# Will this change to a Trainium2 kernel pass its check?

The kernel runs 3 model parts in a row (bertl, mixerl, mpt1b) on the 8 cores of one Trainium2 chip. It is written with Tile and Bass and kept as a source tree under src/, which a build step joins into one file. The check builds it, runs it in the instruction-level simulator with the race detector on, and compares the outputs with a reference. The source before the change passes.

## The change

~~~diff
--- a/src/bertl/oproj.py
+++ b/src/bertl/oproj.py
@@ -32,6 +32,7 @@
     for h, acc in enumerate(halves):
         norm.normalize(k, n1[:, h * 512 : (h + 1) * 512], acc, mean, rstd)
     yield Step(v=3.9)
+    yield Need("columns_b")
     yield Need("mix1_sent")
     ps, tmp = flip(k, n1, N), k.buf("x1_tmp")
     nc.vector.tensor_tensor(out=tmp, in0=ps, in1=column(k["g_a"]), op=ALU.mult)
--- a/src/bertl/plan.py
+++ b/src/bertl/plan.py
@@ -44,8 +44,8 @@
     "hid_rest": Buf((128, 4, 4, 128), "norm", "chan"),
     "part_rest": Buf((128, 4, 1024), "norm", "p.up"),
     "rcv_rest0": Buf((128, 4, 1024), "ffn5", "p.up"),
-    "n2_first": Buf((96, 1024), "norm", "norm", F32),
-    "n2_rest": Buf((64, 1024), "mffn", "p.up", F32),
+    "n2_first": Buf((96, 1024), "norm", "norm"),
+    "n2_rest": Buf((64, 1024), "mffn", "p.up"),
     "y0_first": Buf((96, 1024), "norm", "end"),
     "y0_rest": Buf((64, 1024), "mffn", "end"),
     **{f"y0_all_first{n}": Buf((128, 2, 1024), "tok", "end") for n in range(3)},
--- a/src/bertl/qkv.py
+++ b/src/bertl/qkv.py
@@ -3,17 +3,20 @@
 from src.bertl.inputs import flip_tile
 from src.common.mm import chain_steps
 from src.common.tokens import SEG_TILES
-from src.common.weave import Done, Step
+from src.common.weave import Done, Need, Step
 ALU, ACT = mybir.AluOpType, mybir.ActivationFunctionType
 def lane(k):
     for seg in range(2):
         yield from queries_and_keys(k, seg)
-    for seg in range(2):
-        k.nc.gpsimd.memset(k.keep(f"vA{seg}", k.buf("vA", seg))[:, :, :, HEAD : HEAD + 1], 1.0)
-        yield from values(k, seg, 0, 4)
-        yield from values(k, seg, 4, 1)
-        yield Done(f"v{seg}", 0.2)
-    k["columns_b"].flip()
+def values_lane(k, seg):
+    yield Need(f"qk{seg}" if seg == 0 else "max1")
+    k.nc.gpsimd.memset(k.keep(f"vA{seg}", k.buf("vA", seg))[:, :, :, HEAD : HEAD + 1], 1.0)
+    yield from values(k, seg, 0, 4)
+    yield from values(k, seg, 4, 1)
+    yield Done(f"v{seg}", 0.2)
+    if seg == 1:
+        k["columns_b"].flip()
+        yield Done("columns_b")
 def queries_and_keys(k, seg):
     tiles = SEG_TILES[seg]
     for n in ("qT", "kT", "qA", "kA"):
--- a/src/bertl/scores.py
+++ b/src/bertl/scores.py
@@ -3,23 +3,22 @@
 from src.common.weave import Done, Need, Step
 ALU, AXIS = mybir.AluOpType, mybir.AxisListType
 HALF = SEG // 2
-def lane(k):
-    for seg in range(2):
-        yield Need(f"qk{seg}")
-        mx, mx1, negm = k.buf("mx", seg), k.buf("mx1", seg), k.buf("negm", seg)
+def lane(k, seg):
+    yield Need(f"qk{seg}")
+    mx, mx1, negm = k.buf("mx", seg), k.buf("mx1", seg), k.buf("negm", seg)
+    for t in range(5):
+        for r in range(2):
+            yield tile_max(k, seg, mx, t, r)
+    k.nc.vector.tensor_tensor(out=mx1, in0=mx[:, :, :, 0], in1=mx[:, :, :, 1], op=ALU.max)
+    k.nc.vector.tensor_scalar(out=negm, in0=mx1, scalar1=-1.0, scalar2=None, op0=ALU.mult)
+    yield Step(v=0.3)
+    for h in range(HEADS):
+        ps = k.banks.misc((128, SEG), mybir.dt.bfloat16)
         for t in range(5):
-            for r in range(2):
-                yield tile_max(k, seg, mx, t, r)
-        k.nc.vector.tensor_tensor(out=mx1, in0=mx[:, :, :, 0], in1=mx[:, :, :, 1], op=ALU.max)
-        k.nc.vector.tensor_scalar(out=negm, in0=mx1, scalar1=-1.0, scalar2=None, op0=ALU.mult)
-        yield Step(v=0.3)
-        for h in range(HEADS):
-            ps = k.banks.misc((128, SEG), mybir.dt.bfloat16)
-            for t in range(5):
-                k.nc.tensor.transpose(ps[HEAD : HEAD + 1, t * 128 : (t + 1) * 128], negm[:, t, h : h + 1], k.consts.eye)
-            k.nc.scalar.copy(out=k[f"qA{seg}"][HEAD : HEAD + 1, h, :], in_=ps[HEAD : HEAD + 1, :])
-            yield Step(pe=0.35, s=0.75, slack=0.7)
-        yield Done(f"max{seg}", 0.1)
+            k.nc.tensor.transpose(ps[HEAD : HEAD + 1, t * 128 : (t + 1) * 128], negm[:, t, h : h + 1], k.consts.eye)
+        k.nc.scalar.copy(out=k[f"qA{seg}"][HEAD : HEAD + 1, h, :], in_=ps[HEAD : HEAD + 1, :])
+        yield Step(pe=0.35, s=0.75, slack=0.7)
+    yield Done(f"max{seg}", 0.1)
 def tile_max(k, seg, mx, t, r):
     nc, qT, kT = k.nc, k[f"qT{seg}"], k[f"kT{seg}"]
     banks = [k.banks.single() for _ in range(HEADS)]
--- a/src/common/warm.py
+++ b/src/common/warm.py
@@ -1,6 +1,6 @@
-EVERY = 0.5
-MOST = 20
-SCORES, UNTIL = 20.0, 85.0
+EVERY = 0.45
+MOST = 8
+SCORES = 20.0
 class Warmer:
     def __init__(self, k):
         self.k, self.z = k, k.buf("zeros")
@@ -11,6 +11,6 @@
             for _ in range(n):
                 self.k.nc.tensor.matmul(ps, lhsT=self.z[:, :128], rhs=self.z, start=True, stop=True)
     def fill(self, a, z):
-        if SCORES < a and z < UNTIL:
+        if SCORES < a:
             self.emit(min(int((z - a) / EVERY), MOST), self.k.banks.misc)
 
--- a/src/mixerl/plan.py
+++ b/src/mixerl/plan.py
@@ -11,7 +11,7 @@
     "row_bcd": Buf((128, 1024), "load", Y),
     "b_c16": Buf((128, 8), "load", T),
     "b_fold": Buf((128, 4), "load", Y, F32),
-    "nt": Buf((ROWS, 1024), T, T, F32),
+    "nt": Buf((ROWS, 1024), T, T),
     "h_t": Buf((ROWS, 1024), T, C),
     "hx": Buf((ROWS, 8, 128), "ffn5", T),
     "uT": Buf((128, 4, 128), T, C),
--- a/src/schedule.py
+++ b/src/schedule.py
@@ -15,7 +15,7 @@
     yield from channel_ffn.finish(k, "crit")
     yield from pnorm.lane(k)
 def side_work(k):
-    yield Need("max1")
+    yield Need("columns_b")
     yield Idle("v")
     yield mloads.prepare(k)
     yield Idle("v")
@@ -48,8 +48,8 @@
         mloads.load_rest(k)
         Weaver(k.warmer).run([
             spine(k), tail(k), norm_m.rest(k), channel_ffn.finish(k, "rest"), outputs(k), mlp.finish(k),
-            oproj.lane(k, 0), softmax.lane(k), scores.lane(k), oproj.lane(k, 1), channel_ffn.lane(k, "crit"),
-            channel_norm.residual(k), side_work(k), pfold.lane(k), bffn.lane_first(k), qkv.lane(k), bffn.lane_rest(k),
-            channel_ffn.lane(k, "rest"), mlp.lane(k),
+            oproj.lane(k, 0), softmax.lane(k), scores.lane(k, 0), scores.lane(k, 1), oproj.lane(k, 1),
+            channel_ffn.lane(k, "crit"), channel_norm.residual(k), side_work(k), pfold.lane(k), bffn.lane_first(k),
+            qkv.lane(k), qkv.values_lane(k, 0), qkv.values_lane(k, 1), bffn.lane_rest(k), channel_ffn.lane(k, "rest"), mlp.lane(k),
         ])
 
~~~

## Review

The diff moves the flip of columns_b into values_lane and splits the score lane, so the places that set or use columns_b, Need names and the banks decide much. Which lines of src name columns_b, max0, max1, qk0, v0, v1, n2_first, n2_rest, nt or the Warmer?

~~~text
$ grep -rnE 'columns_b|max1|max\{|qk\{|"v[01]"|v\{seg\}|n2_|"nt"|[wW]armer|banks\.|mix1_sent' src
src/mpt1b/mlp.py:27:        ps, y2 = k.banks.single(), k.buf("y2", c)
src/mpt1b/fold.py:5:    yield Need("mix1_sent")
src/bertl/norm_m.py:6:    n2, y0 = k.buf(f"n2_{which}"), k.keep(f"y0_{which}", k.buf(f"y0_{which}"))
src/bertl/plan.py:47:    "n2_first": Buf((96, 1024), "norm", "norm", F32),
src/bertl/plan.py:48:    "n2_rest": Buf((64, 1024), "mffn", "p.up", F32),
src/bertl/scores.py:8:        yield Need(f"qk{seg}")
src/bertl/scores.py:17:            ps = k.banks.misc((128, SEG), mybir.dt.bfloat16)
src/bertl/scores.py:22:        yield Done(f"max{seg}", 0.1)
src/bertl/scores.py:25:    banks = [k.banks.single() for _ in range(HEADS)]
src/bertl/loads.py:18:    k.keep("columns_b", Columns(k, "b", vectors, nc.gpsimd))
src/bertl/softmax.py:9:        yield Need(f"max{seg}")
src/bertl/softmax.py:14:        yield Need(f"v{seg}")
src/bertl/softmax.py:22:    nc, qA, kA, ps = k.nc, k[f"qA{seg}"], k[f"kA{seg}"], k.banks.pair()
src/bertl/softmax.py:29:    ps, rsum = k.banks.misc((128, 3, HEADS, HEAD + 1)), k.turn("rsum")
src/bertl/qkv.py:15:        yield Done(f"v{seg}", 0.2)
src/bertl/qkv.py:16:    k["columns_b"].flip()
src/bertl/qkv.py:27:            k.warmer.emit(2)
src/bertl/qkv.py:37:    yield Done(f"qk{seg}", 0.2)
src/bertl/qkv.py:39:    ps, at, w = k.banks.misc(), seg * SEG + lo, k[f"w_{which}"]
src/bertl/qkv.py:51:    vA, ps = k[f"vA{seg}"], k.banks.misc((128, 4, 128))
src/bertl/oproj.py:15:        return [k.banks.single()[:N, :] for _ in range(2)]
src/bertl/oproj.py:16:    pair = k.banks.pair()
src/bertl/oproj.py:35:    yield Need("mix1_sent")
src/schedule.py:4:from src.common.warm import Warmer
src/schedule.py:18:    yield Need("max1")
src/schedule.py:42:        k.warmer = Warmer(k)
src/schedule.py:43:        k.warmer.emit(9)
src/schedule.py:49:        Weaver(k.warmer).run([
src/common/flip.py:4:    ps = k.banks.misc((128, blocks, rows), BF16)
src/common/warm.py:4:class Warmer:
src/common/warm.py:10:            ps = bank() if bank else self.k.banks.single()
src/common/warm.py:15:            self.emit(min(int((z - a) / EVERY), MOST), self.k.banks.misc)
src/common/reduce.py:4:        self.k, self.rows, self.left, self.ps = k, rows, left, k.banks.pair()
src/common/columns.py:15:        ps = k.banks.single((128, 1024), mybir.dt.bfloat16)
src/common/ffn.py:8:    ps = k.banks.single()
src/common/ffn.py:14:    ps = k.banks.pair()
src/common/ffn.py:23:    ps = k.banks.single()
src/mixerl/plan.py:14:    "nt": Buf((ROWS, 1024), T, T, F32),
src/mixerl/fold.py:9:    ps, total = k.banks.misc(), k.keep("b_fold", k.buf("b_fold"))
src/mixerl/loads.py:20:    ps = k.banks.misc((128, 6), mybir.dt.bfloat16)
(43 lines in all)
~~~

The grep showed columns_b kept in src/bertl/loads.py:18 and flipped in src/bertl/qkv.py:16, Need names in scores, softmax and schedule, and banks.misc, single and pair used widely. What does src/common/banks.py hold in full, as the change reorders users of the banks?

~~~text
$ grep -rnE '^' src/common/banks.py
1:from concourse import mybir
2:BF16, F32 = mybir.dt.bfloat16, mybir.dt.float32
3:PAIRS, SINGLES, REST = 2, 2, 2
4:class Banks:
5:    def __init__(self, k):
6:        pool = lambda name, bufs: k.stack.enter_context(k.tc.psum_pool(name=name, bufs=bufs))
7:        self.pairs, self.singles, self.rest = pool("pairs", PAIRS), pool("singles", SINGLES), pool("rest", REST)
8:    def pair(self):
9:        return self.pairs.tile([128, 2, 512], F32, tag="pair", name="pair")
10:    def single(self, shape=(128, 512), dtype=F32):
11:        return self.singles.tile(list(shape), dtype, tag="single", name="single")
12:    def misc(self, shape=(128, 512), dtype=F32):
13:        return self.rest.tile(list(shape), dtype, tag="misc", name="misc")
~~~

The first grep pointed to src/schedule.py:49, where the Weaver takes the lanes, and the diff imports Need from src.common.weave. How does the weaver choose the next lane, handle Need and Done, and call the Warmer's fill?

~~~text
$ cat -n src/common/weave.py | sed -n '1,80p'
1	from typing import NamedTuple
2	COLUMNS = 1900.0
3	TINY = 0.065
4	class Step(NamedTuple):
5	    pe: float = 0.0
6	    v: float = 0.0
7	    s: float = 0.0
8	    slack: float = 0.0
9	    lag: float = 0.0
10	class Need(NamedTuple):
11	    event: str
12	class Done(NamedTuple):
13	    event: str
14	    lag: float = 0.0
15	    net: float = 0.0
16	class Idle(NamedTuple):
17	    engine: str
18	def mm(n, columns):
19	    return n * max(columns / COLUMNS, TINY)
20	class Lane:
21	    def __init__(self, work):
22	        self.work, self.ready, self.need, self.last = work, 0.0, None, 0.0
23	class Weaver:
24	    def __init__(self, idle, begin=4.5, warm=17.0, slow=1.6):
25	        self.now, self.clock, self.events, self.net = begin, {"v": begin, "s": begin}, {}, 0.0
26	        self.warm, self.slow, self.idle = warm, slow, idle
27	    def start(self, lane):
28	        if lane.need is None:
29	            return lane.ready
30	        if isinstance(lane.need, Idle):
31	            return max(lane.ready, self.clock[lane.need.engine])
32	        at = self.events.get(lane.need.event)
33	        return None if at is None else max(lane.ready, at)
34	    def step(self, lane):
35	        lane.need = None
36	        try:
37	            op = next(lane.work)
38	        except StopIteration:
39	            return False
40	        if isinstance(op, (Need, Idle)):
41	            lane.need = op
42	        elif isinstance(op, Done):
43	            at = max(self.now, lane.last)
44	            if op.net:
45	                at = self.net = max(self.net, at) + op.net
46	            self.events[op.event] = at + op.lag
47	        else:
48	            self.now += op.pe * (self.slow if self.now < self.warm else 1.0)
49	            lane.last = self.now
50	            for e, cost in (("v", op.v), ("s", op.s)):
51	                if cost:
52	                    self.clock[e] = max(self.clock[e], self.now) + cost
53	                    lane.last = max(lane.last, self.clock[e])
54	            lane.ready = max(self.now, lane.last - op.slack) + op.lag
55	        return True
56	    def run(self, works):
57	        lanes = [Lane(w) for w in works]
58	        while lanes:
59	            starts = [(self.start(x), x) for x in lanes]
60	            lane = next((x for at, x in starts if at is not None and at <= self.now), None)
61	            if lane is None:
62	                known = [at for at, _ in starts if at is not None]
63	                assert known, f"lanes wait for {[x.need for x in lanes]}"
64	                self.idle.fill(self.now, min(known))
65	                self.now = min(known)
66	            elif not self.step(lane):
67	                lanes.remove(lane)
~~~

weave.py:60 takes the first ready lane in list order, and line 66 steps it by one yield, so lanes can interleave at a yield; banks.py:3 gives the misc tag two slots. Columns.flip was not in those lines. The diff makes values a lane of its own: does values, or the projection beside it in src/bertl/qkv.py, hold a misc tile over a yield?

~~~text
$ cat -n src/bertl/qkv.py | sed -n '1,60p'
1	from concourse import mybir
2	from src.bertl.config import HEAD, HEADS, K_STEPS, SCALE, SEG
3	from src.bertl.inputs import flip_tile
4	from src.common.mm import chain_steps
5	from src.common.tokens import SEG_TILES
6	from src.common.weave import Done, Step
7	ALU, ACT = mybir.AluOpType, mybir.ActivationFunctionType
8	def lane(k):
9	    for seg in range(2):
10	        yield from queries_and_keys(k, seg)
11	    for seg in range(2):
12	        k.nc.gpsimd.memset(k.keep(f"vA{seg}", k.buf("vA", seg))[:, :, :, HEAD : HEAD + 1], 1.0)
13	        yield from values(k, seg, 0, 4)
14	        yield from values(k, seg, 4, 1)
15	        yield Done(f"v{seg}", 0.2)
16	    k["columns_b"].flip()
17	def queries_and_keys(k, seg):
18	    tiles = SEG_TILES[seg]
19	    for n in ("qT", "kT", "qA", "kA"):
20	        k.keep(n + str(seg), k.buf(n, seg))
21	    for n in "qk":
22	        k.nc.gpsimd.memset(k[f"{n}A{seg}"][HEAD:, :, :], 0.0)
23	    k.nc.gpsimd.memset(k[f"kA{seg}"][HEAD : HEAD + 1, :, :], 1.0)
24	    for t in tiles[:4]:
25	        yield flip_tile(k, t)
26	        if seg == 0:
27	            k.warmer.emit(2)
28	    if seg == 0:
29	        k["columns_a"].flip()
30	        k.nc.vector.tensor_scalar(out=k.keep("b_q8", k.buf("b_q8")), in0=k["b_q"], scalar1=SCALE, scalar2=None, op0=ALU.mult)
31	    yield from project(k, "q", seg, 0, 512)
32	    yield from project(k, "k", seg, 0, 512)
33	    yield flip_tile(k, tiles[4])
34	    yield from project(k, "q", seg, 512, 128)
35	    yield from project(k, "k", seg, 512, 128)
36	    yield augment(k, seg)
37	    yield Done(f"qk{seg}", 0.2)
38	def project(k, which, seg, lo, n):
39	    ps, at, w = k.banks.misc(), seg * SEG + lo, k[f"w_{which}"]
40	    yield from chain_steps(k, ps[:, :n], [(w[:, j, :], k["xT"][:, j, at : at + n]) for j in range(K_STEPS)], n, 2 if n > 256 else 8)
41	    bias, scale = (k["b_q8"], SCALE) if which == "q" else (k["b_k"], 1.0)
42	    k.nc.scalar.activation(out=k[f"{which}T{seg}"][:, lo : lo + n], in_=ps[:, :n], func=ACT.Identity, bias=bias, scale=scale)
43	    yield Step(s=0.3 + n / 1200, slack=2.0)
44	def augment(k, seg):
45	    for n in ("q", "k"):
46	        src, dst = k[f"{n}T{seg}"], k[f"{n}A{seg}"]
47	        for h in range(HEADS):
48	            k.nc.gpsimd.tensor_copy(out=dst[:HEAD, h, :], in_=src[h * HEAD : (h + 1) * HEAD, :])
49	    return Step()
50	def values(k, seg, lo, n):
51	    vA, ps = k[f"vA{seg}"], k.banks.misc((128, 4, 128))
52	    for t in range(n):
53	        at = seg * SEG + (lo + t) * 128
54	        yield from chain_steps(k, ps[:, t, :], [(k["xT"][:, j, at : at + 128], k["w_v"][:, j, :]) for j in range(K_STEPS)], 128, 8)
55	    k.nc.scalar.copy(out=vA[:, lo : lo + n, :, :HEAD], in_=ps[:, :n, :].rearrange("p t (h e) -> p t h e", h=HEADS))
56	    yield Step(s=0.3 + n * 128 / 1200, slack=2.0)
~~~

Yes: qkv.py:51-55 holds one misc tile over the chain_steps of the token tiles of one call (four, then one), and line 39-42 holds another over the project chain, so values_lane(0) and the seg 1 projection can each own one of two slots at once. softmax.py:29, listed by the first grep, also allocates misc: does that lane hold it over yields, and what guards vA and v{seg}?

~~~text
$ cat -n src/bertl/softmax.py | sed -n '1,50p'
1	from concourse import mybir
2	from src.bertl.config import HEAD, HEADS, SEG
3	from src.bertl.mix import send
4	from src.common.weave import Done, Need, Step
5	ALU, ACT = mybir.AluOpType, mybir.ActivationFunctionType
6	HALF = SEG // 2
7	def lane(k):
8	    for seg in range(2):
9	        yield Need(f"max{seg}")
10	        pT = [k.buf("pT", h) for h in range(HEADS)]
11	        for h in range(HEADS):
12	            for r in range(5):
13	                yield exponentials(k, seg, h, r, pT[h])
14	        yield Need(f"v{seg}")
15	        mix = k.keep(f"mix{seg}", k.buf("mix", seg))
16	        for tiles in ((0, 3), (3, 5)):
17	            yield from weigh(k, seg, *tiles, pT, mix)
18	        send(k, seg)
19	        yield Done(f"mix{seg}_sent")
20	        yield Done(f"mix{seg}", 3.0, 1.7)
21	def exponentials(k, seg, h, r, pT):
22	    nc, qA, kA, ps = k.nc, k[f"qA{seg}"], k[f"kA{seg}"], k.banks.pair()
23	    for c in range(2):
24	        nc.tensor.matmul(ps[:, c, :HALF], lhsT=kA[:, h, r * 128 : (r + 1) * 128], rhs=qA[:, h, c * HALF : (c + 1) * HALF], start=True, stop=True)
25	    nc.scalar.activation(out=pT[:, r, :].rearrange("p (c t) -> p c t", c=2), in_=ps[:, :, :HALF], func=ACT.Exp)
26	    return Step(pe=0.35, s=0.7, slack=0.9)
27	def weigh(k, seg, a, z, pT, mix):
28	    nc, vA, n = k.nc, k[f"vA{seg}"], z - a
29	    ps, rsum = k.banks.misc((128, 3, HEADS, HEAD + 1)), k.turn("rsum")
30	    for t in range(a, z):
31	        for h in range(HEADS):
32	            for r in range(5):
33	                nc.tensor.matmul(ps[:, t - a, h, :], lhsT=pT[h][:, r, t * 128 : (t + 1) * 128], rhs=vA[:, r, h, :], start=r == 0, stop=r == 4)
34	        yield Step(pe=0.37)
35	    nc.vector.reciprocal(out=rsum[:, :n, :], in_=ps[:, :n, :, HEAD])
36	    nc.vector.tensor_tensor(out=mix[:, a:z, :, :], in0=ps[:, :n, :, :HEAD], in1=rsum[:, :n, :].unsqueeze(3).broadcast_to([128, n, HEADS, HEAD]), op=ALU.mult)
37	    yield Step(v=0.2 + n * 0.15)
~~~

Yes: softmax.py:29-36 holds a misc tile over two or three Steps, and line 14 waits for v{seg}. Open hazards: a third misc tile beside project and values; Warmer.fill reading zeros after its memory ends; columns_b used before flip; n2 and nt at half size or read as F32. Which lines name zeros, chain_steps, flip, the columns, n2, nt, vA and their lifetimes?

~~~text
$ grep -rnE 'zeros|def (chain_steps|flip|flip_tile|start|normalize)|[ =(]flip\(|"(vA|xT|w_v|tok|qT|mx|negm|pT)":|Columns\(|n2\b|"nt"|\.fill\(|phase|PHASES' src
src/mpt1b/norm.py:11:    ps = flip(k, n3, ROWS)
src/bertl/norm_m.py:6:    n2, y0 = k.buf(f"n2_{which}"), k.keep(f"y0_{which}", k.buf(f"y0_{which}"))
src/bertl/norm_m.py:11:    norm.affine(k, y0, v, mean, rstd, k["row_gm"][:rows, :], k["row_bm"][:rows, :], n2[:rows, :])
src/bertl/inputs.py:13:def flip_tile(k, t):
src/bertl/inputs.py:14:    ps = flip(k, k["x"][t], 128, strided=True)
src/bertl/plan.py:8:    "xT": Buf((128, 8, 2 * SEG), "load", "proj"),
src/bertl/plan.py:9:    "zeros": Buf((128, 512), "load", "end"),
src/bertl/plan.py:12:    "w_v": Buf((128, 8, 128), "load", "proj"),
src/bertl/plan.py:18:    "qT": Buf((128, SEG), "proj", Z, slots=2),
src/bertl/plan.py:22:    "vA": Buf((128, 5, HEADS, HEAD + 1), "proj", Z, slots=2),
src/bertl/plan.py:23:    "mx": Buf((128, 5, HEADS, 2), "proj", Z, F32, slots=2),
src/bertl/plan.py:25:    "negm": Buf((128, 5, HEADS), "proj", Z, slots=2),
src/bertl/plan.py:26:    "pT": Buf((128, 5, SEG), "proj", Z, slots=2),
src/bertl/loads.py:12:    k.keep("columns_a", Columns(k, "a", {n: w[f"bertl_{n}"] for n in ("b_q", "b_k", "b_v")}, nc.scalar))
src/bertl/loads.py:18:    k.keep("columns_b", Columns(k, "b", vectors, nc.gpsimd))
src/bertl/oproj.py:22:    ps = flip(k, k[f"mixR{seg}"].rearrange("p r f -> p (r f)"), N)
src/bertl/oproj.py:36:    ps, tmp = flip(k, n1, N), k.buf("x1_tmp")
src/common/mm.py:6:def chain_steps(k, out, pairs, columns, each=2):
src/common/flip.py:3:def flip(k, src, rows, blocks=8, strided=False):
src/common/norm.py:16:def normalize(k, out, v, mean, rstd):
src/common/warm.py:6:        self.k, self.z = k, k.buf("zeros")
src/common/weave.py:27:    def start(self, lane):
src/common/weave.py:64:                self.idle.fill(self.now, min(known))
src/common/consts.py:22:        with nc.allow_low_precision("a sum of zeros and one 1"):
src/common/columns.py:13:    def flip(self):
src/mixerl/plan.py:14:    "nt": Buf((ROWS, 1024), T, T, F32),
src/mixerl/channel_norm.py:15:    ps = flip(k, n, ROWS)
src/mixerl/token_norm.py:6:    y0, tmp, h = k["y0_first"], k.buf("nt"), k.buf("h_t")
~~~

plan.py:9 gives zeros until end, so removing UNTIL leaves the warming reads on live memory; flip at flip.py:4 takes misc, and qkv line 33 reaches it through inputs.py:14. Still open is what a third misc allocation meets when two are in use. Where does the Tile library define pool tiles, rotation and release?

~~~text
$ grep -rnE 'def (tile|release|allocate|_alloc\w*|psum_pool|tile_pool|sbuf_pool)\b|deadlock|round.?robin|rotat.*(slot|buf)|oldest' lib/concourse
(library or docs, not printed)
~~~

The grep pointed to lib/concourse/tile_rust.pyi:111, 174 and 808, where the tile method, release and psum_pool are declared, and to the scheduler's deadlock dump in tile_scheduler.py. No rotation rule showed in the forty lines. What does the declaration of tile say of the slot, of release and of a live earlier tile?

~~~text
$ cat -n lib/concourse/tile_rust.pyi | sed -n '100,179p'
(library or docs, not printed)
~~~

The stub gives the tile signature with a tag and bufs but states no rule for reuse. The two-slot misc pool of banks.py:12 still needs that rule. Which docs lines say what a tile allocation waits for when the tag has all its slots in use, and in which order slots go round?

~~~text
$ grep -rnE 'slots?\b.*(tag|bufs|tile|wait|reus|releas)|bufs|deadlock' docs
(library or docs, not printed)
~~~

Tile's page 02-tile.md, lines 33, 48 and 247, says that a tag shares its slots, that overlapping placed tiles still get waits, and that a scheduler takes a free slot or emits a wait. Remaining: can scores(0) want misc while values(0) and the seg 1 projection both hold it? Which Step costs in src/bertl give the order, and where do Need lines stand?

~~~text
$ grep -rnE 'Step\(|Need\(|Idle\(|HEADS, |HEADS =|K_STEPS =|SEG =|, column\(|column\(' src/bertl
src/bertl/norm_m.py:12:    return Step(v=4.2)
src/bertl/norm_m.py:14:    yield Need("x1c2")
src/bertl/norm_m.py:15:    yield Need("first_done")
src/bertl/norm_m.py:20:        yield Need(f"b_first{n}")
src/bertl/norm_m.py:25:    yield Need("b_rest0")
src/bertl/norm_m.py:31:    yield Need("n3_sent")
src/bertl/norm_m.py:32:    yield Idle("v")
src/bertl/config.py:9:K_STEPS = D // P
src/bertl/config.py:10:HEADS = 2
src/bertl/config.py:12:SEG = 640
src/bertl/inputs.py:18:        return Step(pe=0.6, s=1.05, slack=1.0)
src/bertl/inputs.py:20:    return Step(pe=0.6, v=0.75, slack=0.7)
src/bertl/plan.py:1:from src.bertl.config import HEAD, HEADS, SEG, SEG_OWN, WIDTHS
src/bertl/plan.py:20:    "qA": Buf((128, HEADS, SEG), "proj", Z, slots=2),
src/bertl/plan.py:21:    "kA": Buf((128, HEADS, SEG), "proj", Z, slots=2),
src/bertl/plan.py:22:    "vA": Buf((128, 5, HEADS, HEAD + 1), "proj", Z, slots=2),
src/bertl/plan.py:23:    "mx": Buf((128, 5, HEADS, 2), "proj", Z, F32, slots=2),
src/bertl/plan.py:28:    "mix": Buf((128, 5, HEADS, HEAD), "proj", "ffn", slots=2),
src/bertl/ffn.py:22:        yield Need(f"x1_{n}")
src/bertl/ffn.py:36:    yield Need("x1_3")
src/bertl/ffn.py:37:    yield Need("b_first2")
src/bertl/ffn.py:44:    yield Need("m_crit_sent")
src/bertl/scores.py:2:from src.bertl.config import HEAD, HEADS, SEG
src/bertl/scores.py:8:        yield Need(f"qk{seg}")
src/bertl/scores.py:15:        yield Step(v=0.3)
src/bertl/scores.py:21:            yield Step(pe=0.35, s=0.75, slack=0.7)
src/bertl/scores.py:31:    return Step(pe=0.35, v=0.9, slack=0.75)
src/bertl/softmax.py:2:from src.bertl.config import HEAD, HEADS, SEG
src/bertl/softmax.py:9:        yield Need(f"max{seg}")
src/bertl/softmax.py:14:        yield Need(f"v{seg}")
src/bertl/softmax.py:26:    return Step(pe=0.35, s=0.7, slack=0.9)
src/bertl/softmax.py:29:    ps, rsum = k.banks.misc((128, 3, HEADS, HEAD + 1)), k.turn("rsum")
src/bertl/softmax.py:34:        yield Step(pe=0.37)
src/bertl/softmax.py:36:    nc.vector.tensor_tensor(out=mix[:, a:z, :, :], in0=ps[:, :n, :, :HEAD], in1=rsum[:, :n, :].unsqueeze(3).broadcast_to([128, n, HEADS, HEAD]), op=ALU.mult)
src/bertl/softmax.py:37:    yield Step(v=0.2 + n * 0.15)
src/bertl/qkv.py:2:from src.bertl.config import HEAD, HEADS, K_STEPS, SCALE, SEG
src/bertl/qkv.py:43:    yield Step(s=0.3 + n / 1200, slack=2.0)
src/bertl/qkv.py:49:    return Step()
src/bertl/qkv.py:56:    yield Step(s=0.3 + n * 128 / 1200, slack=2.0)
src/bertl/oproj.py:11:def column(c):
(47 lines in all)
~~~

The Step lines show tile_max needs v=0.9 each (scores.py:31), flip_tile pe=0.6, and the projection s=0.3 + n / 1200 after its chain (qkv.py:43), so values(0) can likely be starved in mid-hold when scores(0) reaches scores.py:17 during a projection. Does Tile reorder PE past an instruction that waits for a misc slot, or keep emission order?

~~~text
$ grep -rnE 'priorit|[Ii]n.order|program order|reorder|free pool|slot wait|slot_wait|out.of.order' docs/trainium-docs/programming-models/02-tile.md
(library or docs, not printed)
~~~

02-tile.md line 110 says the default scheduler lets an idle engine take the best ready instruction, and that a manual schedule changes this, so a third misc tile is likely fatal if emission order is kept. Which src lines set the Tile context, its scheduling mode and the pool placement, and how does chain_steps in src/common/mm.py yield?

~~~text
$ grep -rnE 'TileContext|[Mm]anual|priorit|reuse_waits|[Ss]cheduler|in_order|auto_bufs|each\b|tc\.[a-z_]*(sched|order)|offset=|"proj"|PHASES|^ORDER|columns=|Step\(pe=mm' src
src/mpt1b/mlp.py:31:        yield Step(pe=mm(2, WIDTH), v=0.7)
src/mpt1b/fold.py:6:    g, each = k["g_p"], 4
src/mpt1b/fold.py:8:        w, v = k[f"w_pup{j // each}"][:, j % each, :], k[f"w_pup{2 + j // each}"][:, j % each, :]
src/mpt1b/loads.py:15:        self.parts, self.each = [k[f"{name}{x}"] for x in range(n)], steps // n
src/mpt1b/loads.py:18:        return self.parts[j // self.each][p, j % self.each, cols]
src/bertl/plan.py:6:    "x0": Buf((128, 5, 1024), "load", "proj"),
src/bertl/plan.py:7:    "x1": Buf((128, 5, 1024), "load", "proj"),
src/bertl/plan.py:8:    "xT": Buf((128, 8, 2 * SEG), "load", "proj"),
src/bertl/plan.py:10:    "w_q": Buf((128, 8, 128), "load", "proj"),
src/bertl/plan.py:11:    "w_k": Buf((128, 8, 128), "load", "proj"),
src/bertl/plan.py:12:    "w_v": Buf((128, 8, 128), "load", "proj"),
src/bertl/plan.py:13:    "rows_a": Buf((16, 128), "load", "proj"),
src/bertl/plan.py:14:    "rows_b": Buf((96, 128), "load", "proj"),
src/bertl/plan.py:17:    "b_q8": Buf((128, 1), "load", "proj", F32),
src/bertl/plan.py:18:    "qT": Buf((128, SEG), "proj", Z, slots=2),
src/bertl/plan.py:19:    "kT": Buf((128, SEG), "proj", Z, slots=2),
src/bertl/plan.py:20:    "qA": Buf((128, HEADS, SEG), "proj", Z, slots=2),
src/bertl/plan.py:21:    "kA": Buf((128, HEADS, SEG), "proj", Z, slots=2),
src/bertl/plan.py:22:    "vA": Buf((128, 5, HEADS, HEAD + 1), "proj", Z, slots=2),
src/bertl/plan.py:23:    "mx": Buf((128, 5, HEADS, 2), "proj", Z, F32, slots=2),
src/bertl/plan.py:24:    "mx1": Buf((128, 5, HEADS), "proj", Z, F32, slots=2),
src/bertl/plan.py:25:    "negm": Buf((128, 5, HEADS), "proj", Z, slots=2),
src/bertl/plan.py:26:    "pT": Buf((128, 5, SEG), "proj", Z, slots=2),
src/bertl/plan.py:27:    "rsum": Buf((128, 3, HEADS), "proj", Z, F32, slots=4),
src/bertl/plan.py:28:    "mix": Buf((128, 5, HEADS, HEAD), "proj", "ffn", slots=2),
src/schedule.py:40:    with k.tc.manual_schedule(engines=ENGINES):
src/common/mm.py:6:def chain_steps(k, out, pairs, columns, each=2):
src/common/mm.py:10:        if j % each == each - 1:
src/common/mm.py:11:            yield Step(pe=mm(each, columns))
src/common/reduce.py:13:        return Step(pe=mm(2, 512))
src/common/reduce.py:23:        return Step(pe=mm(8, 128))
src/common/arena.py:45:        return self.pool.tile(list(b.shape), b.dtype, offset=self.at[name] + slot * b.slot_bytes, name=f"{name}_{self.made}")
src/common/order.py:4:    k.tc.add_manual_dep(later.ins, earlier.ins.name, info, reason=reason)
src/common/ffn.py:12:    return Step(pe=mm(steps, n), s=gelu_cost(n), slack=gelu_cost(n))
src/common/ffn.py:21:    return Step(pe=mm(2 * steps, 512), slack=max(cost.values()), **cost)
src/common/ffn.py:26:    return Step(pe=mm(steps, 512), slack=0.65, **{who: 0.65})
src/plan.py:6:MOMENTS = ("load", "proj", "att", "oproj", "ffn", "ffn5", "norm", "tok", "chan", "mffn", "p.up", "p.down", "end")
src/build.py:3:The modules import each other as usual, by full path: "from src.common.arena import place", "from src.common import arena".
src/build.py:4:The walk starts at src/main.py. In the joined file each module's top-level names get the module's path as a prefix, so two
src/mixerl/token_mix.py:18:    yield Step(pe=mm(32, 128), s=1.4)
(41 lines in all)
~~~

The grep showed schedule.py:40 opens manual_schedule over ENGINES, likely fixing emission order per engine, and mm.py:10-11 yields after every group, so held misc tiles straddle other lanes. Closed: zeros lives to end. Open: arena placement for halved n2 and nt, bf16 rounding, other users of columns_b, xT's later last read. Does the changed kernel stop on a cycle through misc slots?

## Verdict

1. The change makes values a lane beside qkv.lane, splits scores by segment and lets warming run later.
2. Before, qkv.lane ran project and values in turn, so it held one misc tile at a time. banks.py:3 and 12 give misc two slots.
3. Now values (qkv.py:51-55) keeps one misc tile across four chains, and the segment 1 project (39-42) keeps another across Steps of two matmuls (mm.py:10-11). weave.py:60 takes the first ready lane, and values_lane(0) stands behind qkv.lane, so it likely starts while the flips wait and is then starved between chains.
4. scores.lane(k, 0) stands ahead of both. After ten tile_max Steps of v=0.9, scores.py:17 likely asks for a third misc tile while project holds one and values the other.
5. The transposes then wait for a slot whose last matmuls are emitted behind them on the same tensor engine. 02-tile.md allows reordering by default, but schedule.py:40 sets a manual schedule, which likely keeps emission order. That is a cycle.
6. weigh (softmax.py:29-37) follows v{seg}, so its own segment's values are finished; it can still meet values of segment 1.
7. zeros lives to end (plan.py:9), so late warming reads live memory. oproj and side_work wait for columns_b; its other users were not read and stay open. The bf16 n2 and nt, their placement and the later reads of xT are open, weighed lower.

Forecast: deadlock.

## The check

~~~text
tile_stack_bertl_mixerl_mpt1b.py: 47 modules, 1210 lines
E   concourse.bass_interp.DeadlockException: Deadlock detected!
E   Tile misc_550 (needed by I-551, InstMatmult from src/bertl/scores.py:18) is waiting for a slot of tag 'misc' (without tag= or offset=, a tile's tag is its name) of pool 'rest' (bufs=2); all of that tag's slots are held by misc_417, misc_541.
E   If the tiles on a line above must be live at the same time, raise bufs= for their tag or give some of them another tag.
Core 0 deadlocked waiting for tile slot misc_550 (space=PSUM, bytes=262144, tag=Some("misc_rest_104")) in I-551
(cores stuck: [0]; every core's waits and its program are in check.log)
1 failed
~~~

## Finding the cause

The build did stop on a misc slot: misc_550 at scores.py:18 waits while misc_417 and misc_541 hold both. What further waits does check.log print?

~~~text
$ grep -rnE 'misc_417|misc_541|misc_550|qkv\.py|mm\.py' check.log
17:Core 0, ins I-557, InstActivation from src/bertl/qkv.py:45 deadlocked waiting for instruction I-556, InstTensorCopy from src/bertl/scores.py:19 to start in instruction I-557
18:Core 0, ins I-560, InstTensorCopy from src/bertl/qkv.py:51 deadlocked waiting for instruction I-557, InstActivation from src/bertl/qkv.py:45 to complete in instruction I-560
19:Core 0, ins I-561, InstTensorCopy from src/bertl/qkv.py:51 deadlocked waiting for instruction I-557, InstActivation from src/bertl/qkv.py:45 to complete in instruction I-561
20:Core 0, ins I-562, InstMatmult from src/common/mm.py:9 deadlocked waiting for instruction I-555, InstMatmult from src/bertl/scores.py:18 to start in instruction I-562
21:Core 0, ins I-563, InstMatmult from src/common/mm.py:9 deadlocked waiting for instruction I-562, InstMatmult from src/common/mm.py:9 to start in instruction I-563
22:Core 0, ins I-564, InstMatmult from src/common/mm.py:9 deadlocked waiting for instruction I-563, InstMatmult from src/common/mm.py:9 to start in instruction I-564
23:Core 0, ins I-565, InstMatmult from src/common/mm.py:9 deadlocked waiting for instruction I-564, InstMatmult from src/common/mm.py:9 to start in instruction I-565
24:Core 0, ins I-566, InstMatmult from src/common/mm.py:9 deadlocked waiting for instruction I-565, InstMatmult from src/common/mm.py:9 to start in instruction I-566
25:Core 0, ins I-567, InstMatmult from src/common/mm.py:9 deadlocked waiting for instruction I-566, InstMatmult from src/common/mm.py:9 to start in instruction I-567
26:Core 0, ins I-568, InstMatmult from src/common/mm.py:9 deadlocked waiting for instruction I-567, InstMatmult from src/common/mm.py:9 to start in instruction I-568
27:Core 0, ins I-569, InstMatmult from src/common/mm.py:9 deadlocked waiting for instruction I-568, InstMatmult from src/common/mm.py:9 to start in instruction I-569
28:Core 0, ins I-575, InstMatmult from src/bertl/scores.py:27 deadlocked waiting for instruction I-569, InstMatmult from src/common/mm.py:9 to start in instruction I-575
34:Core 0, ins I-579, InstMatmult from src/common/mm.py:9 deadlocked waiting for instruction I-569, InstMatmult from src/common/mm.py:9 to start in instruction I-579
35:Core 0, ins I-579, InstMatmult from src/common/mm.py:9 deadlocked waiting for instruction I-576, InstMatmult from src/bertl/scores.py:27 to start in instruction I-579
36:Core 0, ins I-580, InstMatmult from src/common/mm.py:9 deadlocked waiting for instruction I-569, InstMatmult from src/common/mm.py:9 to start in instruction I-580
37:Core 0, ins I-580, InstMatmult from src/common/mm.py:9 deadlocked waiting for instruction I-579, InstMatmult from src/common/mm.py:9 to start in instruction I-580
38:Core 0, ins I-581, InstMatmult from src/common/mm.py:9 deadlocked waiting for instruction I-580, InstMatmult from src/common/mm.py:9 to start in instruction I-581
[cut]
~~~

The patch is to alter the chain that values yields from in qkv.py:54. src/common/mm.py defined chain_steps in an earlier grep. What helpers does that file offer for a chain without a yield, and what arguments do they take?

~~~text
$ cat -n src/common/mm.py | sed -n '1,30p'
1	from src.common.weave import Step, mm
2	def chain(k, out, pairs):
3	    pairs = list(pairs)
4	    for j, (lhs, rhs) in enumerate(pairs):
5	        k.nc.tensor.matmul(out, lhsT=lhs, rhs=rhs, start=j == 0, stop=j == len(pairs) - 1)
6	def chain_steps(k, out, pairs, columns, each=2):
7	    pairs = list(pairs)
8	    for j, (lhs, rhs) in enumerate(pairs):
9	        k.nc.tensor.matmul(out, lhsT=lhs, rhs=rhs, start=j == 0, stop=j == len(pairs) - 1)
10	        if j % each == each - 1:
11	            yield Step(pe=mm(each, columns))
~~~

The changed qkv.py now holds values_lane. What do lines 1 to 60 read in the changed file?

~~~text
$ cat -n src/bertl/qkv.py | sed -n '1,62p'
1	from concourse import mybir
2	from src.bertl.config import HEAD, HEADS, K_STEPS, SCALE, SEG
3	from src.bertl.inputs import flip_tile
4	from src.common.mm import chain_steps
5	from src.common.tokens import SEG_TILES
6	from src.common.weave import Done, Need, Step
7	ALU, ACT = mybir.AluOpType, mybir.ActivationFunctionType
8	def lane(k):
9	    for seg in range(2):
10	        yield from queries_and_keys(k, seg)
11	def values_lane(k, seg):
12	    yield Need(f"qk{seg}" if seg == 0 else "max1")
13	    k.nc.gpsimd.memset(k.keep(f"vA{seg}", k.buf("vA", seg))[:, :, :, HEAD : HEAD + 1], 1.0)
14	    yield from values(k, seg, 0, 4)
15	    yield from values(k, seg, 4, 1)
16	    yield Done(f"v{seg}", 0.2)
17	    if seg == 1:
18	        k["columns_b"].flip()
19	        yield Done("columns_b")
20	def queries_and_keys(k, seg):
21	    tiles = SEG_TILES[seg]
22	    for n in ("qT", "kT", "qA", "kA"):
23	        k.keep(n + str(seg), k.buf(n, seg))
24	    for n in "qk":
25	        k.nc.gpsimd.memset(k[f"{n}A{seg}"][HEAD:, :, :], 0.0)
26	    k.nc.gpsimd.memset(k[f"kA{seg}"][HEAD : HEAD + 1, :, :], 1.0)
27	    for t in tiles[:4]:
28	        yield flip_tile(k, t)
29	        if seg == 0:
30	            k.warmer.emit(2)
31	    if seg == 0:
32	        k["columns_a"].flip()
33	        k.nc.vector.tensor_scalar(out=k.keep("b_q8", k.buf("b_q8")), in0=k["b_q"], scalar1=SCALE, scalar2=None, op0=ALU.mult)
34	    yield from project(k, "q", seg, 0, 512)
35	    yield from project(k, "k", seg, 0, 512)
36	    yield flip_tile(k, tiles[4])
37	    yield from project(k, "q", seg, 512, 128)
38	    yield from project(k, "k", seg, 512, 128)
39	    yield augment(k, seg)
40	    yield Done(f"qk{seg}", 0.2)
41	def project(k, which, seg, lo, n):
42	    ps, at, w = k.banks.misc(), seg * SEG + lo, k[f"w_{which}"]
43	    yield from chain_steps(k, ps[:, :n], [(w[:, j, :], k["xT"][:, j, at : at + n]) for j in range(K_STEPS)], n, 2 if n > 256 else 8)
44	    bias, scale = (k["b_q8"], SCALE) if which == "q" else (k["b_k"], 1.0)
45	    k.nc.scalar.activation(out=k[f"{which}T{seg}"][:, lo : lo + n], in_=ps[:, :n], func=ACT.Identity, bias=bias, scale=scale)
46	    yield Step(s=0.3 + n / 1200, slack=2.0)
47	def augment(k, seg):
48	    for n in ("q", "k"):
49	        src, dst = k[f"{n}T{seg}"], k[f"{n}A{seg}"]
50	        for h in range(HEADS):
51	            k.nc.gpsimd.tensor_copy(out=dst[:HEAD, h, :], in_=src[h * HEAD : (h + 1) * HEAD, :])
52	    return Step()
53	def values(k, seg, lo, n):
54	    vA, ps = k[f"vA{seg}"], k.banks.misc((128, 4, 128))
55	    for t in range(n):
56	        at = seg * SEG + (lo + t) * 128
57	        yield from chain_steps(k, ps[:, t, :], [(k["xT"][:, j, at : at + 128], k["w_v"][:, j, :]) for j in range(K_STEPS)], 128, 8)
58	    k.nc.scalar.copy(out=vA[:, lo : lo + n, :, :HEAD], in_=ps[:, :n, :].rearrange("p t (h e) -> p t h e", h=HEADS))
59	    yield Step(s=0.3 + n * 128 / 1200, slack=2.0)
~~~

In check.log the copy at qkv.py:58 waits behind projection and softmax work that waits on scores.py:18. mm.py:2 offers chain without a yield. One hazard stayed open: does Columns.flip need the slots that oproj holds, and what does it set?

~~~text
$ cat -n src/common/columns.py | sed -n '1,30p'
1	from concourse import mybir
2	from src.common.stream import Load, issue
3	class Columns:
4	    def __init__(self, k, group, vectors, engine):
5	        self.k, self.raw, self.cols, self.at = k, k.buf(f"rows_{group}"), k.buf(f"cols_{group}"), 0
6	        loads = []
7	        for name, v in vectors.items():
8	            n = v.shape[0] // 128
9	            k.keep(name, self.cols[:, self.at : self.at + n])
10	            loads.append(Load(self.raw[self.at : self.at + n, :], v.rearrange("(j p) -> j p", p=128)))
11	            self.at += n
12	        issue(k, loads, engine)
13	    def flip(self):
14	        k, n = self.k, self.at
15	        ps = k.banks.single((128, 1024), mybir.dt.bfloat16)
16	        k.nc.tensor.transpose(ps[:, :n], self.raw[:n, :], k.consts.eye[:n, :n])
17	        k.nc.vector.tensor_copy(out=self.cols[:, :n], in_=ps[:, :n])
~~~

The first review grep showed oproj.py:15-16 taking both singles or a pair, and the change adds a Need to oproj.lane. Does any misc, single or pair tile stay in use across Need("columns_b") in oproj.lane?

~~~text
$ cat -n src/bertl/oproj.py | sed -n '8,46p'
8	from src.common.weave import Done, Need, Step
9	ALU = mybir.AluOpType
10	N = SEG_OWN
11	def column(c):
12	    return c.unsqueeze(2).broadcast_to([128, K_STEPS, N])
13	def accumulators(k, seg):
14	    if seg == 0:
15	        return [k.banks.single()[:N, :] for _ in range(2)]
16	    pair = k.banks.pair()
17	    return [pair[:N, h, :] for h in range(2)]
18	def lane(k, seg):
19	    nc = k.nc
20	    yield Need(f"mix{seg}")
21	    mixT, w_o, own = k.buf("mixT", seg), k["w_o"], k[f"x_own{seg}"]
22	    ps = flip(k, k[f"mixR{seg}"].rearrange("p r f -> p (r f)"), N)
23	    nc.vector.tensor_tensor(out=mixT, in0=ps, in1=column(k["b_v"]), op=ALU.add)
24	    yield Step(pe=0.4, v=0.85)
25	    halves = accumulators(k, seg)
26	    for h, acc in enumerate(halves):
27	        cols = slice(h * 512, (h + 1) * 512)
28	        pairs = [(k.consts.eye_ones, own[:, cols])] + [(mixT[:, j, :], w_o[:, j, cols]) for j in range(K_STEPS)]
29	        yield from chain_steps(k, acc, pairs, 512, 3)
30	    n1 = k.buf("n1", seg)
31	    mean, rstd = norm.stats(k, halves, N, EPS)
32	    for h, acc in enumerate(halves):
33	        norm.normalize(k, n1[:, h * 512 : (h + 1) * 512], acc, mean, rstd)
34	    yield Step(v=3.9)
35	    yield Need("columns_b")
36	    yield Need("mix1_sent")
37	    ps, tmp = flip(k, n1, N), k.buf("x1_tmp")
38	    nc.vector.tensor_tensor(out=tmp, in0=ps, in1=column(k["g_a"]), op=ALU.mult)
39	    for n, (part_seg, a, z) in enumerate(PARTS):
40	        if part_seg == seg:
41	            yield from share(k, n, tmp[:, :, a * OWN : z * OWN], WIDTHS[n])
42	def share(k, n, scaled, width):
43	    x1T, every = (k.keep(f"{b}{n}", k.buf(f"{b}{n}")) for b in ("x1T", "x1_all"))
44	    k.nc.vector.tensor_tensor(out=x1T, in0=scaled, in1=k["b_a"].unsqueeze(2).broadcast_to([128, K_STEPS, width]), op=ALU.add)
45	    yield Step(pe=0.2, v=0.9)
46	    to_all(k, every.rearrange("p r j t -> p r (j t)"), x1T.rearrange("p j t -> p (j t)"), stream=f"x1_{n % 2}")
~~~

Columns.flip (columns.py:15-17) takes a single and frees it in one pass, and oproj.py:31-33 last uses its accumulators before Need("columns_b"), so no bank is held across that Need. This patch is to test whether values tiles that are filled and emptied without a yield end the misc cycle.

The message names misc_550, needed by the transposes at src/bertl/scores.py:18, while misc_417 and misc_541 hold both slots of pool rest. Likely misc_417 is the tile of values (qkv.py:54) and misc_541 that of the segment 1 projection (qkv.py:42). The change made values a lane of its own, and its yield inside qkv.py:57 lets qkv.lane and scores.lane(k, 0) go on while its tile is half filled. The projection then takes the second slot, and the scores lane asks for a third between projection Steps. The manual schedule keeps emission order on each engine it lists: I-562 at mm.py:9 waits for I-555 at scores.py:18 to start, and I-627, the copy at qkv.py:58 that empties the values tile, stands still later. Neither slot can be freed.

~~~diff
--- a/src/bertl/qkv.py
+++ b/src/bertl/qkv.py
@@ -1,9 +1,9 @@
 from concourse import mybir
 from src.bertl.config import HEAD, HEADS, K_STEPS, SCALE, SEG
 from src.bertl.inputs import flip_tile
-from src.common.mm import chain_steps
+from src.common.mm import chain, chain_steps
 from src.common.tokens import SEG_TILES
-from src.common.weave import Done, Need, Step
+from src.common.weave import Done, Need, Step, mm
 ALU, ACT = mybir.AluOpType, mybir.ActivationFunctionType
 def lane(k):
     for seg in range(2):
@@ -11,8 +11,8 @@
 def values_lane(k, seg):
     yield Need(f"qk{seg}" if seg == 0 else "max1")
     k.nc.gpsimd.memset(k.keep(f"vA{seg}", k.buf("vA", seg))[:, :, :, HEAD : HEAD + 1], 1.0)
-    yield from values(k, seg, 0, 4)
-    yield from values(k, seg, 4, 1)
+    for lo, n in ((0, 2), (2, 2), (4, 1)):
+        yield values(k, seg, lo, n)
     yield Done(f"v{seg}", 0.2)
     if seg == 1:
         k["columns_b"].flip()
@@ -54,7 +54,7 @@
     vA, ps = k[f"vA{seg}"], k.banks.misc((128, 4, 128))
     for t in range(n):
         at = seg * SEG + (lo + t) * 128
-        yield from chain_steps(k, ps[:, t, :], [(k["xT"][:, j, at : at + 128], k["w_v"][:, j, :]) for j in range(K_STEPS)], 128, 8)
+        chain(k, ps[:, t, :], [(k["xT"][:, j, at : at + 128], k["w_v"][:, j, :]) for j in range(K_STEPS)])
     k.nc.scalar.copy(out=vA[:, lo : lo + n, :, :HEAD], in_=ps[:, :n, :].rearrange("p t (h e) -> p t h e", h=HEADS))
-    yield Step(s=0.3 + n * 128 / 1200, slack=2.0)
+    return Step(pe=mm(n * K_STEPS, 128), s=0.3 + n * 128 / 1200, slack=2.0)
 
~~~

The build should get past scores.py:18, since a values tile is now filled and copied out before another lane is stepped, so that a projection and one short user fit in two misc slots. The check then likely passes; the unread placement of the halved n2 and nt remains a risk.

~~~text
tile_stack_bertl_mixerl_mpt1b.py: 47 modules, 1210 lines
Relative error of output 0 in the simulator: 4.189e-03
Relative error of output 1 in the simulator: 5.452e-03
Relative error of output 2 in the simulator: 6.147e-03
1 passed
~~~

The fix was run again with one part left out at a time (lines of the changed kernel):
- src/bertl/qkv.py:4: needed; without it: E   NameError: name 'chain' is not defined
- src/bertl/qkv.py:6: needed; without it: E   NameError: name 'mm' is not defined
- src/bertl/qkv.py:14: needed; without it: E   AttributeError: 'float' object has no attribute 'pe'
- src/bertl/qkv.py:57: needed; without it: E   AttributeError: 'generator' object has no attribute 'pe'
- src/bertl/qkv.py:59: needed; without it: E   AttributeError: 'generator' object has no attribute 'pe'

## Why

The build stopped in Tile's scheduler: misc_550, needed at src/bertl/scores.py:18, found both misc slots of pool rest held by misc_417 and misc_541. The change put values and project in separate lanes, each keeping a misc tile across yields, so a scores lane could ask for a third. In check.log I-562 (mm.py:9) waits for I-555 (scores.py:18) to start, and the projection's activation I-557 (qkv.py:45) for the copy I-556 (scores.py:19). That misc_417 belongs to values and misc_541 to project is inferred. With values filled and copied before it yields, the check passed; the patch also regrouped its tiles, and no run separates the two. In these runs two misc slots sufficed when values and project ran in turn, or when values issued its copy before yielding; separate values and project lanes that both yielded while holding a misc tile deadlocked once the scores lane asked for a third.

Read before the verdict: src/common/weave.py:1-80, src/bertl/qkv.py:1-60, src/bertl/softmax.py:1-50, lib/concourse/tile_rust.pyi:100-179.
